# Will this change to a Trainium2 kernel pass its check?

The kernel runs 3 model parts in a row (gte, moonl, ernie) on the 8 cores of one Trainium2 chip. It is written with Tile and Bass and kept as a source tree under src/, which a build step joins into one file. The check builds it, runs it in the instruction-level simulator with the race detector on, and compares the outputs with a reference. The source before the change passes.

## The change

~~~diff
--- a/src/common/ffn.py
+++ b/src/common/ffn.py
@@ -2,7 +2,7 @@
 from src.common.mm import accumulate, cost
 LEAST = -44.0
 def buffers(lane, n, first, last):
-    return [(f"{lane}_ff_{x}{i}", (128, n), F32, first, last) for x, n in (("act", n), ("gate", 256)) for i in range(2)]
+    return [(f"{lane}_ff_{x}{i}", (128, n), F32, first, last) for x in ("act", "gate") for i in range(2)]
 def gelu_gate(cx, lane, gate, up, out):
     rows, n = gate.shape
     act = cx.new(f"{lane}_ff_act{cx.turn(lane + 'act', 2)}")[:rows, :n]
--- /dev/null
+++ b/src/common/gated.py
@@ -0,0 +1,55 @@
+from src.common.ctx import ACT, ALU
+from src.common.ffn import LEAST
+class Counter:
+    def __init__(self, engine, sem):
+        self.engine, self.sem, self.count = engine, sem, 0
+    def after(self, *waits):
+        for sem, value in waits:
+            self.engine.wait_ge(sem, value)
+        return self.engine
+    def did(self, instruction):
+        instruction.then_inc(self.sem, 1)
+        self.count += 1
+        return self.sem, self.count
+def gelu(pe, act, dve, m, gate, work, idle):
+    mark = act.did(act.after((pe, 2 * m + 1), *idle).activation(work[0], gate, ACT.Gelu_apprx_tanh))
+    return mark, mark, work[0]
+def silu(pe, act, dve, m, gate, work, idle):
+    g, e = work
+    free = dve.did(dve.after((pe, 2 * m + 1), *idle).tensor_scalar(g, gate, LEAST, None, ALU.max))
+    mark = act.did(act.after(free).activation(e, g, ACT.Exp, scale=-1.0))
+    mark = act.did(act.after(mark).activation(e, e, ACT.Ln, bias=1.0))
+    mark = act.did(act.after(mark).activation(e, e, ACT.Exp, scale=-1.0))
+    return free, mark, (g, e)
+def run(cx, tiles, n, wg, wu, rhs, hid, kind, works, reads):
+    nc, pipe = cx.nc, cx.pipe
+    banks = [cx.banks.get(b) for b in ("fa", "fa", "att", "att")]
+    act, dve = Counter(nc.scalar, pipe.act), Counter(nc.vector, pipe.dve)
+    done = {}
+    with cx.tc.tile_critical(name="hidden", done=done):
+        free, ready = {}, {}
+        def product(m):
+            mark, value = ready.pop(m)
+            rows = tiles[m]
+            if isinstance(value, tuple):
+                mark = dve.did(dve.after(mark).tensor_tensor(value[0], value[0], value[1], ALU.mult))
+                value = value[0]
+            up = banks[2 + m % 2][:rows, :n]
+            free["up", m] = dve.did(dve.after(mark, (pipe.pe, 2 * m + 2)).tensor_tensor(hid[:rows, m, :], value, up, ALU.mult))
+        for m, rows in enumerate(tiles):
+            for which, weights, bank in (("gate", wg, banks[m % 2]), ("up", wu, banks[2 + m % 2])):
+                if (which, m - 2) in free:
+                    nc.tensor.wait_ge(*free[which, m - 2])
+                for i, (lhsT, x) in enumerate(zip(weights(m), rhs)):
+                    step = nc.tensor.matmul(bank[:rows, :n], lhsT=lhsT, rhs=x, start=i == 0, stop=i == len(rhs) - 1)
+                step.then_inc(pipe.pe, 1)
+                if which == "gate":
+                    work = [t[:rows, :n] for t in works[m % 2]]
+                    free["gate", m], *ready_m = kind(pipe.pe, act, dve, m, banks[m % 2][:rows, :n], work, [free["up", m - 2]] if m > 1 else [])
+                    ready[m] = tuple(ready_m)
+                    if m:
+                        product(m - 1)
+        product(len(tiles) - 1)
+        used = banks + [hid] + [t for pair in works for t in pair]
+        done.update({(pipe.pe, 2 * len(tiles)): reads, (act.sem, act.count): used, (dve.sem, dve.count): used})
+
--- a/src/gte/ffn.py
+++ b/src/gte/ffn.py
@@ -1,4 +1,4 @@
-from src.common import ffn, mm, weights
+from src.common import ffn, gated, mm, weights
 from src.common.ctx import ACT
 from src.common.rsqrt import TABLES
 from src.gte.config import CHUNK, FF
@@ -10,7 +10,14 @@
     by_k = lambda w: lambda m: [w(k)[:, mm.column(m)] for k in range(6)]
     if c == 0:
         nc.scalar.preload_act_table(ACT.Gelu_apprx_tanh)
-    yield from ffn.hidden(cx, s, FF, CHUNK, by_k(wg), by_k(wu), [x[:, :, k, :] for k in range(6)], hid, ffn.gelu_gate)
+    args = by_k(wg), by_k(wu), [x[:, :, k, :] for k in range(6)]
+    if c == 0:
+        works = [[cx.new(f"a_ff_act{i}")] for i in range(2)]
+        reads = [cx.t(f"g_w{n}{i}") for n in "gu" for i in range(2)] + [cx.t("g_xga")]
+        gated.run(cx, FF, CHUNK, *args, hid, gated.gelu, works, reads)
+        yield 6 * mm.cost(CHUNK, 6), 0.8
+    else:
+        yield from ffn.hidden(cx, s, FF, CHUNK, *args, hid, ffn.gelu_gate)
     if c == 1:
         nc.scalar.preload_act_table_set(TABLES)
         cx.arena.passed.add("gelu")
--- a/src/moonl/ffn.py
+++ b/src/moonl/ffn.py
@@ -1,4 +1,4 @@
-from src.common import ffn, mm, weights
+from src.common import ffn, gated, mm, weights
 from src.moonl.config import CHUNK, FF
 def run(cx, c):
     nc, s = cx.nc, "ab"[c]
@@ -6,7 +6,14 @@
     hid, part = cx.t(f"m_hid{s}"), cx.t(f"m_part{s}")
     x = cx.t(f"m_h2g{s}")[:].rearrange("p r (k t) -> p r k t", k=8)
     by_k = lambda w: lambda m: [w(k)[:, m * 128 : m * 128 + FF[m]] for k in range(8)]
-    yield from ffn.hidden(cx, s, FF, CHUNK, by_k(wg), by_k(wu), [x[:, :, k, :] for k in range(8)], hid, ffn.silu_gate)
+    args = by_k(wg), by_k(wu), [x[:, :, k, :] for k in range(8)]
+    if c == 0:
+        works = [[cx.new(f"a_ff_{x}{i}") for x in ("gate", "act")] for i in range(2)]
+        reads = [cx.t(f"m_w{n}{i}") for n in "gu" for i in range(2)] + [cx.t("m_h2ga")]
+        gated.run(cx, FF, CHUNK, *args, hid, gated.silu, works, reads)
+        yield 6 * mm.cost(CHUNK, 8), 0.8
+    else:
+        yield from ffn.hidden(cx, s, FF, CHUNK, *args, hid, ffn.silu_gate)
     yield from ffn.down(cx, s, 8, FF, CHUNK, cx.t("m_wd0"), hid, part)
     yield 0.0, 0.5 + cx.xch.scatter(f"m_partg{s}", part[:].rearrange("p r k t -> p r (k t)"))
 
~~~

## Review

The change moves the chunk 0 hidden products of gte and moonl into a critical section with hand-made semaphore waits. src/common/ffn.py holds the code the change replaces. How do hidden, gelu_gate and silu_gate use banks, tiles and dimensions before the change?

~~~text
$ cat -n src/common/ffn.py | sed -n '1,47p'
1	from src.common.ctx import ACT, ALU, F32
2	from src.common.mm import accumulate, cost
3	LEAST = -44.0
4	def buffers(lane, n, first, last):
5	    return [(f"{lane}_ff_{x}{i}", (128, n), F32, first, last) for x, n in (("act", n), ("gate", 256)) for i in range(2)]
6	def gelu_gate(cx, lane, gate, up, out):
7	    rows, n = gate.shape
8	    act = cx.new(f"{lane}_ff_act{cx.turn(lane + 'act', 2)}")[:rows, :n]
9	    cx.nc.scalar.activation(act, gate, ACT.Gelu_apprx_tanh)
10	    yield
11	    cx.nc.vector.tensor_tensor(out, act, up(), ALU.mult)
12	def silu_gate(cx, lane, gate, up, out):
13	    nc = cx.nc
14	    rows, n = gate.shape
15	    i = cx.turn(lane + "act", 2)
16	    g, e = (cx.new(f"{lane}_ff_{x}{i}")[:rows, :n] for x in ("gate", "act"))
17	    nc.vector.tensor_scalar(g, gate, LEAST, None, ALU.max)
18	    nc.scalar.activation(e, g, ACT.Exp, scale=-1.0)
19	    nc.scalar.activation(e, e, ACT.Ln, bias=1.0)
20	    nc.scalar.activation(e, e, ACT.Exp, scale=-1.0)
21	    nc.vector.tensor_tensor(g, g, e, ALU.mult)
22	    yield
23	    nc.vector.tensor_tensor(out, g, up(), ALU.mult)
24	def hidden(cx, lane, tiles, n, wg, wu, rhs, hid, gate):
25	    for m, rows in enumerate(tiles):
26	        pg = cx.banks.get("f" + lane)
27	        accumulate(cx, pg[:rows, :n], list(zip(wg(m), rhs)))
28	        pu = []
29	        rest = gate(cx, lane, pg[:rows, :n], lambda: pu[0][:rows, :n], hid[:rows, m, :])
30	        next(rest)
31	        yield cost(n, len(rhs)), 0.0
32	        pu.append(cx.banks.get("f" + lane))
33	        accumulate(cx, pu[0][:rows, :n], list(zip(wu(m), rhs)))
34	        next(rest, None)
35	        yield cost(n, len(rhs)), 0.0 if m < len(tiles) - 1 else 0.8
36	def down(cx, lane, outs, tiles, n, weights, hid, part):
37	    put = lambda m, sums: (part[:, :, m, :], sums.rearrange("p (r t) -> p r t", r=8))
38	    groups = [[(weights[:rows, k, m * 128 : m * 128 + 128], hid[:rows, k, :]) for k, rows in enumerate(tiles)] for m in range(outs)]
39	    if lane == "a":
40	        cx.pipe.run("down", groups, ("fa", "fa", "att", "att"), n, put, [weights, hid], part)
41	        yield outs * cost(n, len(tiles)), 0.0
42	        return
43	    for m, pairs in enumerate(groups):
44	        ps = cx.banks.get("f" + lane)
45	        accumulate(cx, ps[:, :n], pairs)
46	        (cx.nc.scalar.copy if m % 2 else cx.nc.vector.tensor_copy)(*put(m, ps[:, :n]))
47	        yield cost(n, len(tiles)), 0.0
~~~

The new module takes cx.pipe and reads its semaphores as pipe.pe, pipe.act and pipe.dve. Where does src/main.py, the entry, create the pipe?

~~~text
$ cat -n src/main.py | sed -n '1,35p'
1	from src.common.arena import Arena
2	from src.common.banks import Banks
3	from src.common.ctx import BF, Ctx
4	from src.common.exchange import Exchange
5	from src.common.pipeline import Pipeline
6	from src.common.stream import Stream
7	from src import schedule
8	ALL8, PAIR4 = ("core_a", "core_b", "hbm"), ("core_a", "core_b")
9	def input_shard_spec():
10	    spec = {}
11	    for n in "qkv":
12	        spec[f"gte_w_{n}"] = (None, PAIR4)
13	        spec[f"gte_b_{n}"] = (PAIR4,)
14	    for layer in ("gte", "moonl", "ernie"):
15	        spec[f"{layer}_w_gate"] = spec[f"{layer}_w_up"] = (None, ALL8)
16	        spec[f"{layer}_w_down"] = (ALL8, None)
17	    spec["moonl_w_q"] = spec["moonl_w_lift"] = (None, ALL8)
18	    spec["ernie_w_q"] = spec["ernie_w_k"] = spec["ernie_w_v"] = (None, "hbm")
19	    spec["ernie_w_o"] = ("hbm", None)
20	    spec["ernie_k_past"] = spec["ernie_v_past"] = (PAIR4, "hbm", None, None)
21	    return spec
22	def tile_stack_gte_moonl_ernie_kernel(tc, ins, outs):
23	    cx = Ctx(tc, ins, outs)
24	    cx.arena, cx.stream, cx.pipe, cx.vec = Arena(schedule.TIMES), Stream(cx), Pipeline(cx), schedule.VECTORS
25	    cx.arena.add(schedule.buffers())
26	    cx.arena.solve()
27	    with tc.tile_pool(name="arena", bufs=1) as cx.arena.live, tc.psum_pool(name="banks", bufs=1) as psum:
28	        cx.banks = Banks(psum)
29	        dest = {}
30	        for name, (shape, dtype, last) in schedule.messages().items():
31	            buffer = cx.t(name) if last else tc.nc.dram_tensor(name, list(shape), dtype)
32	            dest[name] = buffer[:, :, :]
33	        cx.xch = Exchange(cx, dest)
34	        with cx.xch.open() as cx.xch.handle, tc.manual_schedule():
35	            schedule.run(cx)
~~~

src/common/ffn.py shows that gate and up shared banks under one key per lane, and main.py builds Pipeline(cx). How does the pipeline's own critical section handle pe, act and dve counts and done?

~~~text
$ cat -n src/common/pipeline.py | sed -n '1,24p'
1	class Pipeline:
2	    def __init__(self, cx):
3	        self.cx = cx
4	        self.pe, self.act, self.dve = (cx.tc.alloc_semaphore(f"pipe_{n}") for n in ("pe", "act", "dve"))
5	    def run(self, name, groups, banks, columns, put, reads, out):
6	        nc, last = self.cx.nc, len(groups) - 1
7	        tiles = [self.cx.banks.get(bank) for bank in banks]
8	        copiers = ((nc.vector.tensor_copy, nc.vector, self.dve), (nc.scalar.copy, nc.scalar, self.act))
9	        turns = [m % 2 for m in range(last + 1)]
10	        done = {(self.pe, last + 1): list(reads)}
11	        for side, (_, _, sem) in enumerate(copiers):
12	            done[sem, turns.count(side)] = tiles + [out]
13	        with self.cx.tc.tile_critical(name=name, done=done):
14	            for m, pairs in enumerate(groups):
15	                ps = tiles[m % len(tiles)][:, :columns]
16	                behind = m - len(tiles)
17	                if behind >= 0:
18	                    nc.tensor.wait_ge(copiers[turns[behind]][2], turns[: behind + 1].count(turns[behind]))
19	                for i, (lhsT, rhs) in enumerate(pairs):
20	                    step = nc.tensor.matmul(ps, lhsT=lhsT, rhs=rhs, start=i == 0, stop=i == len(pairs) - 1)
21	                step.then_inc(self.pe, 1)
22	                copy, engine, sem = copiers[turns[m]]
23	                engine.wait_ge(self.pe, m + 1)
24	                copy(*put(m, ps)).then_inc(sem, 1)
~~~

main.py adds schedule.buffers() to an Arena and solves it before any tile exists. How does arena.py place tiles by lifetime, and how does it handle changed sizes?

~~~text
$ cat -n src/common/arena.py | sed -n '1,41p'
1	from math import prod
2	from src.common.ctx import F32, I32
3	LIMIT = 212_832
4	REST = 1.0
5	class Arena:
6	    def __init__(self, times):
7	        self.times, self.specs, self.offsets, self.passed = times, {}, {}, set()
8	    def add(self, rows):
9	        for name, shape, dtype, first, last in rows:
10	            begin, end = self.times[first][0], self.times[last][1]
11	            assert name not in self.specs and begin <= end, name
12	            size = prod(shape[1:]) * (4 if dtype in (F32, I32) else 2)
13	            self.specs[name] = (list(shape), dtype, begin, end, -(-size // 32) * 32, last)
14	    def apart(self, a, b):
15	        (_, _, f, l, _, _), (_, _, g, m, _, _) = self.specs[a], self.specs[b]
16	        return l + REST < g or m + REST < f
17	    def solve(self):
18	        size, span = (lambda n: self.specs[n][4]), (lambda n: self.specs[n][3] - self.specs[n][2])
19	        keys = [lambda n, a=a: (-size(n) * (span(n) + a), -size(n)) for a in (1, 5, 20, 60, 200)]
20	        keys += [lambda n: (-span(n), -size(n)), lambda n: (self.specs[n][2], -span(n)), lambda n: (-self.specs[n][3], -span(n))]
21	        self.top, self.offsets = min((self.fit(sorted(self.specs, key=key)) for key in keys), key=lambda fit: fit[0])
22	        assert self.top <= LIMIT, f"the plan needs {self.top} bytes of {LIMIT}"
23	    def fit(self, names):
24	        offsets = {}
25	        for name in names:
26	            size, spot = self.specs[name][4], 0
27	            for lo, hi in sorted((at, at + self.specs[o][4]) for o, at in offsets.items() if not self.apart(o, name)):
28	                if spot + size <= lo:
29	                    break
30	                spot = max(spot, hi)
31	            offsets[name] = spot
32	        return max(offsets[n] + self.specs[n][4] for n in names), offsets
33	    def before(self, name):
34	        lo, hi, first = self.offsets[name], self.offsets[name] + self.specs[name][4], self.specs[name][2]
35	        return [o for o, s in self.specs.items() if s[3] < first and self.offsets[o] < hi and lo < self.offsets[o] + s[4]]
36	    def holders(self, name):
37	        return [o for o in self.before(name) if self.specs[o][5] not in self.passed]
38	    def tile(self, name):
39	        assert not self.holders(name), f"{name} begins while its bytes hold {self.holders(name)}"
40	        shape, dtype = self.specs[name][:2]
41	        return self.live.tile(shape, dtype, name=name, tag=name, offset=self.offsets[name])
~~~

main.py calls schedule.run after the arena is solved. How does schedule.py order the three models, and what lifetimes and buffers does it give?

~~~text
$ cat -n src/schedule.py | sed -n '1,80p'
1	from src.common import consts
2	from src.common.vectors import Vectors
3	from src.common.rsqrt import TABLES
4	from src.common.weave import chain, weave
5	from src.gte import attn as g_attn, ffn as g_ffn, front as g_front, loads as g_loads, oproj as g_oproj, out as g_out, plan as g_plan
6	from src.moonl import attn as m_attn, ffn as m_ffn, latent as m_latent, loads as m_loads, oproj as m_oproj, out as m_out, plan as m_plan, prep as m_prep, qkv as m_qkv
7	from src.ernie import attn as e_attn, cache as e_cache, ffn as e_ffn, loads as e_loads, oproj as e_oproj, out as e_out, plan as e_plan, prep as e_prep, qkv as e_qkv
8	TIMES = {
9	    "boot": (-16, -16), "g_front": (-14, -2), "prep": (22, 46), "columns": (22, 57.5), "g_att": (0, 23.4),
10	    "go_a": (12.9, 32), "go_b": (21.4, 39.7), "gf_a": (30, 51.7), "gf_b": (37.7, 61.4), "gl_a": (49.7, 67.7),
11	    "gl_b": (59.5, 81.3), "mq_a": (65.7, 71.4), "mt_a": (69.4, 76.3), "mo_a": (74.3, 89), "mq_b": (79.3, 85),
12	    "mt_b": (83, 99), "rows_a": (87, 91.5), "mf_a": (89.5, 107.1), "mo_b": (97, 112.8), "mu_a": (105.1, 114),
13	    "rows_b": (110.8, 120.1), "eq": (117.6, 134.6), "mf_b": (118.1, 139.1), "ea": (132.6, 144), "mu_b": (140.8, 151.5),
14	    "eo": (142, 152.5), "ef": (150.5, 155.6), "eu": (153.6, 163.5), "cache": (50, 92)}
15	BUFFERS = (g_plan.buffers, m_plan.buffers, e_plan.buffers)
16	MESSAGES = (g_plan.messages, m_plan.messages, e_plan.messages)
17	VECTORS = Vectors((
18	    ("g_g_a", 6), ("g_b_a", 6), ("g_g_m", 6), ("g_b_m", 6),
19	    ("m_g_a", 8), ("m_g_c", 2), ("m_g_m", 8), ("e_g_a", 8), ("e_g_m", 8)))
20	NAMES = {"g": "gte", "m": "moonl", "e": "ernie"}
21	def messages():
22	    return {n: m for plan in MESSAGES for n, m in plan().items()}
23	def buffers():
24	    rows = list(consts.BUFFERS) + VECTORS.buffers
25	    for plan in BUFFERS:
26	        rows += plan()
27	    return rows + [(n, shape, dtype, "boot", last) for n, (shape, dtype, last) in messages().items() if last]
28	def boot(cx):
29	    cx.pid = cx.nc.vector.partition_id()
30	    g_loads.boot(cx)
31	    cx.nc.scalar.preload_act_table_set(TABLES)
32	    consts.build(cx)
33	    VECTORS.load(cx, lambda name: cx.ins[f"{NAMES[name[0]]}_{name[2:]}"])
34	    m_loads.tables(cx)
35	    e_loads.early(cx)
36	    g_loads.weights(cx)
37	    g_loads.ffn_weights(cx)
38	    m_loads.early(cx)
39	    for b in range(3):
40	        e_loads.keys(cx, b)
41	    m_loads.weights(cx)
42	    for b in range(3, 6):
43	        e_loads.keys(cx, b)
44	    e_loads.weights(cx, "q", "k", "v")
45	    e_loads.values(cx)
46	    e_loads.weights(cx, "o", "gate", "up", "down")
47	def lane(cx, c):
48	    s, stage = "ab"[c], cx.stage
49	    yield from stage("go_" + s, g_oproj.run(cx, c))
50	    yield from stage("gf_" + s, g_ffn.run(cx, c))
51	    cx.stream.held = True
52	    yield from cx.after("gelu")
53	    yield from stage("gl_" + s, g_out.run(cx, c), m_latent.run(cx, c))
54	    yield from stage("mq_" + s, m_qkv.run(cx, c))
55	    yield from stage("mt_" + s, m_attn.run(cx, c))
56	    yield from stage("mo_" + s, m_oproj.run(cx, c))
57	    cx.stream.held = False
58	    yield from stage("rows_" + s, *([g_out.store(cx, 0), g_out.store(cx, 1)] if c == 0 else [cx.after("mu_a"), m_out.store(cx, 0)]))
59	    yield from stage("mf_" + s, m_ffn.run(cx, c))
60	def rows(cx):
61	    yield from cx.after("mf_b")
62	    yield from cx.stage("mu_b", m_out.run(cx, 1), cx.after("e_part"), m_out.store(cx, 1))
63	def keep_warm(cx, rank, gap):
64	    if gap > 2.5:
65	        ps = cx.banks.get("fb" if rank == 1 else "fa")
66	        for _ in range(int(min(gap, 6.0) * 0.4 / 0.107)):
67	            cx.nc.tensor.matmul(ps[:, :128], lhsT=cx.ones[:], rhs=cx.ones[:], start=True, stop=True)
68	def ernie(cx):
69	    yield from cx.after("mu_a")
70	    yield from cx.stage("eq", e_qkv.run(cx))
71	    yield from cx.stage("ea", e_attn.run(cx))
72	    yield from cx.stage("eo", e_oproj.run(cx), cx.mark("e_part"), e_oproj.join(cx))
73	    yield from cx.stage("ef", e_ffn.run(cx))
74	    yield from cx.stage("eu", e_out.run(cx))
75	def run(cx):
76	    def after(now):
77	        cx.clock = now
78	        cx.stream.pump()
79	        if not cx.stream.queue:
80	            cx.store()
~~~

Those files showed that pipeline.py waits on absolute counts of the same pe, act and dve semaphores, and that arena.py packs by size and lifetime. Hazards to settle: gate buffer width; memory placement; shared semaphore counts. schedule.py shows that gf and mf run in lane stages. How does gte/plan.py define the buffers, their first and last stages, and g_wg or g_wu?

~~~text
$ cat -n src/gte/plan.py | sed -n '1,54p'
1	from src.common import ffn, norms, weights
2	from src.common.ctx import BF, F32
3	LANES = "ab"
4	def buffers():
5	    rows = [(f"g_w{n}", (128, 6, 192), BF, "boot", "g_att" if n == "v" else "g_front") for n in "qkv"]
6	    rows += [(f"g_x{i}", (128, 768), BF, "boot", "g_front") for i in range(5)]
7	    rows += [
8	        ("g_brow", (1, 3, 192), BF, "boot", "g_front"),
9	        ("g_bcol", (128, 3), F32, "boot", "g_att"),
10	        ("g_bkeep", (128, 2), F32, "boot", "g_att"),
11	        ("g_xT", (128, 6, 2, 8, 40), BF, "boot", "g_att"),
12	        ("g_xoT", (128, 6, 80), BF, "boot", "go_b"),
13	        ("g_wo0", (128, 4, 768), BF, "boot", "go_b"),
14	        ("g_wo1", (128, 4, 768), BF, "boot", "go_b"),
15	        ("g_v", (128, 5, 2, 66), BF, "boot", "g_att"),
16	        ("g_qown", (128, 640), BF, "boot", "g_att"),
17	        ("g_qshared", (128, 320), BF, "boot", "g_att"),
18	        ("g_krot", (128, 640), BF, "g_front", "g_att"),
19	        ("g_keep", (128, 2), F32, "boot", "g_att"),
20	        ("g_parity", (128, 3), F32, "boot", "g_front"),
21	    ]
22	    for n, k, m, per in (("g", 6, 384, 3), ("u", 6, 384, 3), ("d", 3, 768, 3)):
23	        rows += weights.buffers(f"g_w{n}", k, m, per, "boot", "gf_b")
24	    for n in ("cos", "sin"):
25	        rows += [(f"g_{n}", (128, 5, 32), BF, "boot", "g_front"), (f"g_tm{n}", (128, 5, 2, 2, 32), BF, "boot", "g_front"),
26	                 (f"g_tab{n}", (128, 1, 2, 8, 40), BF, "boot", "g_front")]
27	    for n in "qk":
28	        rows += [(f"g_{n}{x}", (128, 640), BF, "g_front", "g_front") for x in ("plain", "sin", "cos")]
29	    rows += [(f"g_p{i}", (128, 5, 320), BF, "g_att", "g_att") for i in range(3)] + [(f"g_recip{i}", (128, 3), F32, "g_att", "g_att") for i in range(3)]
30	    rows += [(f"g_nrm{s}", (128, 3, 128), BF, "g_att", "g_att") for s in LANES]
31	    rows += [(f"g_diag{i}", (128, 128), BF, "g_att", "g_att") for i in range(8)]
32	    rows += [(f"att_top{i}", (128, 1), F32, "g_att", "mt_b") for i in range(4)]
33	    for s in LANES:
34	        rows += [
35	            (f"g_mix{s}", (128, 8, 40), BF, "g_att", "g_att"),
36	            (f"g_r{s}", (128, 6, 40), F32, f"go_{s}", f"go_{s}"),
37	            (f"g_r2{s}", (128, 6, 40), F32, f"gl_{s}", f"gl_{s}"),
38	            (f"g_x1f{s}", (128, 6, 40), F32, f"go_{s}", f"gl_{s}"),
39	            (f"g_x1{s}", (128, 6, 40), BF, f"go_{s}", f"go_{s}"),
40	            (f"g_hid{s}", (128, 3, 320), BF, f"gf_{s}", f"gf_{s}"),
41	            (f"g_part{s}", (128, 8, 6, 40), BF, f"gf_{s}", f"gf_{s}"),
42	            (f"g_y{s}", (128, 6, 40), BF, f"gl_{s}", "mo_b"),
43	            (f"g_rows{s}", (40, 768), BF, "rows_a", "rows_a"),
44	        ]
45	        rows += norms.buffers(s, 8, 40, "go_a", "eu") + ffn.buffers(s, 320, "gf_a", "eu")
46	    return rows
47	def messages():
48	    m = {}
49	    for s in LANES:
50	        m[f"g_mixg{s}"] = ((128, 8, 40), BF, f"go_{s}")
51	        m[f"g_xg{s}"] = ((128, 8, 240), BF, f"gf_{s}")
52	        m[f"g_partg{s}"] = ((128, 8, 240), BF, f"gl_{s}")
53	        m[f"g_rowsg{s}"] = ((8, 40, 768), BF, None)
54	    return m
~~~

gte/plan.py is the companion of moonl/plan.py, which the silu half of the change depends on. Which buffers does moonl/plan.py give for m_h2ga, m_wg, m_wu and m_hida, and when do they end?

~~~text
$ cat -n src/moonl/plan.py | sed -n '1,52p'
1	from src.common import weights
2	from src.common.ctx import BF, F32
3	def buffers():
4	    rows = [
5	        ("m_wkv", (128, 8, 288), BF, "boot", "gl_b"),
6	        ("m_wq", (128, 8, 192), BF, "boot", "columns"),
7	        ("m_wl", (128, 2, 256), BF, "boot", "columns"),
8	        ("m_wqr", (128, 2, 8, 128), BF, "gf_b", "mq_b"),
9	        ("m_wkr", (128, 2, 8, 4, 32), BF, "gf_b", "gl_b"),
10	        ("m_wlr", (128, 2, 2, 128), BF, "gf_b", "mq_b"),
11	        ("m_v", (128, 4, 2, 66), BF, "prep", "mt_b"),
12	    ]
13	    for n, k, m, per, last in (("o", 8, 1024, 2, "mo_b"), ("g", 8, 352, 4, "mf_b"), ("u", 8, 352, 4, "mf_b"), ("d", 3, 1024, 3, "mf_b")):
14	        rows += weights.buffers(f"m_w{n}", k, m, per, "gf_a", last)
15	    for n in ("cos", "sin"):
16	        rows += [(f"m_{n}", (128, 4, 16), BF, "boot", "prep"), (f"m_tm{n}", (128, 4, 4, 2, 16), BF, "prep", "prep"),
17	                 (f"m_all{n}", (128, 512), BF, "prep", "prep"), (f"m_tabo{n}", (128, 64), BF, "prep", "gl_b")]
18	    for h in range(2):
19	        rows += [(f"m_tab{h}", (128, 512), BF, "prep", "mq_b"), (f"m_k{h}", (128, 512), BF, "mq_a", "mt_b")]
20	        for c, s in enumerate("ab"):
21	            rows += [(f"m_p{h}{c}", (128, 4, 256), BF, "mt_" + s, "mt_" + s), (f"m_q{h}{c}", (128, 256), BF, "mq_" + s, "mt_" + s)]
22	            rows += [(f"m_diag{h}{2 * c + i}", (128, 128), BF, "mt_" + s, "mt_" + s) for i in range(2)]
23	    for s in "ab":
24	        rows += [
25	            (f"m_h{s}", (128, 8, 32), BF, f"gl_{s}", f"gl_{s}"),
26	            (f"m_lat{s}", (128, 2, 32), F32, f"gl_{s}", f"gl_{s}"),
27	            (f"m_ka{s}", (128, 32), F32, f"gl_{s}", f"gl_{s}"),
28	            (f"m_kb{s}", (128, 32), F32, f"gl_{s}", f"gl_{s}"),
29	            (f"m_l{s}", (128, 3, 32), BF, f"gl_{s}", f"gl_{s}"),
30	            (f"m_latT{s}", (128, 2, 256), BF, f"mq_{s}", f"mq_{s}"),
31	            (f"m_mix{s}", (128, 8, 32), BF, f"mt_{s}", f"mt_{s}"),
32	            (f"m_nrm{s}", (128, 2, 128), BF, f"mt_{s}", f"mt_{s}"),
33	            (f"m_recip0{s}", (128, 2), F32, f"mt_{s}", f"mt_{s}"),
34	            (f"m_recip1{s}", (128, 2), F32, f"mt_{s}", f"mt_{s}"),
35	            (f"m_x2{s}", (128, 8, 32), F32, f"mo_{s}", f"mu_{s}"),
36	            (f"m_h2{s}", (128, 8, 32), BF, f"mo_{s}", f"mo_{s}"),
37	            (f"m_hid{s}", (128, 3, 256), BF, f"mf_{s}", f"mf_{s}"),
38	            (f"m_part{s}", (128, 8, 8, 32), BF, f"mf_{s}", f"mf_{s}"),
39	            (f"m_y{s}", (128, 8, 32), BF, f"mu_{s}", "mu_b"),
40	            (f"m_rows{s}", (32, 1024), BF, "rows_b" if s == "a" else "mu_b", "mu_b"),
41	        ]
42	    return rows
43	def messages():
44	    m = {}
45	    for s in "ab":
46	        m[f"m_hg{s}"] = ((128, 8, 256), BF, f"mq_{s}")
47	        m[f"m_lg{s}"] = ((128, 8, 96), BF, f"mq_{s}")
48	        m[f"m_mixg{s}"] = ((128, 8, 32), BF, f"mo_{s}")
49	        m[f"m_h2g{s}"] = ((128, 8, 256), BF, f"mf_{s}")
50	        m[f"m_partg{s}"] = ((128, 8, 256), BF, f"mu_{s}")
51	        m[f"m_rowsg{s}"] = ((8, 32, 1024), BF, None)
52	    return m
~~~

pipeline.py passed done to tile_critical, with absolute waits that assume counts starting at zero. Where do the pages define tile_critical and the meaning of done?

~~~text
$ grep -rnE tile_critical docs
(library or docs, not printed)
~~~

The plans showed one buffers call per lane at n 320 through eu, and m_h2ga as a message. The docs search pointed to programming-models/02-tile.md lines 86 to 140. What do done, entry waits and semaphore counts mean there?

~~~text
$ cat -n docs/trainium-docs/programming-models/02-tile.md | sed -n '110,178p'
(library or docs, not printed)
~~~

The pages say done counts start at each entry. What remains open is memory: four gate tiles grow by 256 bytes each from gf_a to eu. Which ernie buffers are live then, and how large are they?

~~~text
$ cat -n src/ernie/plan.py | sed -n '1,42p'
1	from src.common import weights
2	from src.common.ctx import BF, F32
3	def buffers():
4	    rows = [(f"e_kc{i}", (128, 11, 128), BF, "go_b" if i < 3 else "gf_b", "cache") for i in range(6)]
5	    rows += [(f"e_vc{i}", (128, 11, 128), BF, "gl_a", "ea") for i in range(6)]
6	    for n, k, m, per, first, last in (("q", 8, 1024, 2, "mt_b", "eq"), ("k", 8, 128, 8, "mt_b", "eq"), ("v", 8, 128, 8, "mt_b", "eq"),
7	                                      ("o", 8, 1024, 2, "mf_a", "eo"), ("g", 8, 384, 4, "mf_a", "ef"), ("u", 8, 384, 4, "mf_a", "ef"),
8	                                      ("d", 3, 1024, 3, "mf_a", "ef")):
9	        rows += weights.buffers(f"e_w{n}", k, m, per, first, last)
10	    rows += [
11	        ("e_kT", (128, 6, 11, 128), BF, "cache", "ea"),
12	        ("e_cs", (1, 2, 64), BF, "boot", "prep"),
13	        ("e_rep", (1, 2, 64, 2), BF, "prep", "prep"),
14	        ("e_tr", (128, 2), F32, "prep", "prep"),
15	        ("e_turn", (128, 64, 2), BF, "prep", "eq"),
16	        ("e_swap", (128, 64, 2), BF, "prep", "prep"),
17	        ("e_mask", (6, 6, 8), BF, "prep", "ea"),
18	        ("e_y1", (128, 8, 24), BF, "mu_a", "mu_a"),
19	        ("e_xo", (128, 8, 6), BF, "eq", "eq"),
20	        ("e_ho", (128, 8, 6), BF, "eq", "eq"),
21	        ("e_qk", (128, 54), BF, "eq", "eq"),
22	        ("e_q", (128, 6, 8), BF, "eq", "ea"),
23	        ("e_kn", (128, 6), BF, "eq", "ea"),
24	        ("e_vn", (6, 128), BF, "eq", "ea"),
25	        ("e_top", (128, 2, 48), F32, "ea", "ea"),
26	        ("e_mx", (48, 1), F32, "ea", "ea"),
27	        ("e_diag", (48, 48), BF, "ea", "ea"),
28	        ("e_p", (128, 11, 48), BF, "ea", "ea"),
29	        ("e_pn", (6, 48), BF, "ea", "ea"),
30	        ("e_rz", (128, 48), F32, "ea", "ea"),
31	        ("e_mix", (128, 6, 8), BF, "ea", "eo"),
32	        ("e_part", (128, 48), F32, "eo", "eo"),
33	        ("e_x2", (128, 8, 24), F32, "eo", "eu"),
34	        ("e_h2", (128, 8, 24), BF, "eo", "ef"),
35	        ("e_hid", (128, 3, 24), BF, "ef", "ef"),
36	        ("e_last", (128, 192), BF, "ef", "ef"),
37	        ("e_y", (128, 8, 24), BF, "eu", "eu"),
38	        ("e_rows", (24, 1024), BF, "eu", "eu"),
39	    ]
40	    return rows
41	def messages():
42	    return {"e_xg": ((128, 8, 192), BF, "eo"), "e_og": ((128, 8, 48), F32, "eo"), "e_yg": ((128, 8, 192), BF, "eu")}
~~~

The ernie rows put e_kc, e_vc, e_kT and the ernie weights beside the m_w tiles near 50 and 89.5, close to LIMIT 212832. Which sizes do norms.buffers, consts.BUFFERS and Vectors.buffers in src/common give for the same sum, and how long do they live?

~~~text
$ grep -rnE '\(128|BUFFERS|def buffers|F32, |BF, "|return \[|"boot"|"eu"|KT|SEQS' src/common
src/common/mm.py:11:    return [(a, min(a + 512, n)) for a in range(0, n, 512)]
src/common/arena.py:2:from src.common.ctx import F32, I32
src/common/arena.py:12:            size = prod(shape[1:]) * (4 if dtype in (F32, I32) else 2)
src/common/arena.py:35:        return [o for o, s in self.specs.items() if s[3] < first and self.offsets[o] < hi and lo < self.offsets[o] + s[4]]
src/common/arena.py:37:        return [o for o in self.before(name) if self.specs[o][5] not in self.passed]
src/common/stream.py:46:        return [(dst, src)]
src/common/stream.py:47:    return [(dst[:, k], src[:, k]) for k in range(dst.shape[1])]
src/common/consts.py:4:BUFFERS = [(n, (128, 128), d, "boot", "eu") for n, d in (
src/common/consts.py:6:BUFFERS += [("eps5", (128, 1), F32, "boot", "eu"), ("eps6", (128, 1), F32, "boot", "eu")]
src/common/consts.py:9:    for name, _, _, _, _ in BUFFERS:
src/common/vectors.py:9:        self.buffers = [("vec_rows", (n, 128), BF, "boot", "g_att"), ("vec_cols", (128, n), F32, "boot", "eu")]
src/common/weights.py:3:def buffers(name, k, m, per, first, last):
src/common/weights.py:5:    return [(f"{name}{i}", (128, min(per, k - i * per), m), BF, first, last) for i in range(-(-k // per))]
src/common/ffn.py:4:def buffers(lane, n, first, last):
src/common/ffn.py:5:    return [(f"{lane}_ff_{x}{i}", (128, n), F32, first, last) for x, n in (("act", n), ("gate", 256)) for i in range(2)]
src/common/rsqrt.py:1:from src.common.ctx import ACT, ALU, F32, I32
src/common/rsqrt.py:5:def buffers(lane, n, first, last):
src/common/rsqrt.py:6:    return [(f"{lane}_rs_{x}", (128, n), F32, first, last) for x in "lyt"]
src/common/norms.py:3:def buffers(lane, k, n, first, last):
src/common/norms.py:5:        (f"{lane}_n_c", (128, k, n), F32, first, last), (f"{lane}_n_sq", (128, k, n), BF, first, last),
src/common/norms.py:6:        (f"{lane}_n_r", (128, k, n), BF, first, last)]
src/common/norms.py:51:    rstd = on_act(cx, lane, n, ss, 1.0 / (128 * len(index)), eps)
~~~

The search showed lines 4 and 6 of consts.py, but not line 5. How many constant tiles live from boot to eu?

~~~text
$ cat -n src/common/consts.py | sed -n '1,22p'
1	from concourse.masks import make_identity
2	from src.common.ctx import ALU, BF, F32
3	NEG = -1.0e30
4	BUFFERS = [(n, (128, 128), d, "boot", "eu") for n, d in (
5	    ("ident_f", F32), ("ident", BF), ("ones", BF), ("mask_q", BF), ("mask_k", BF), ("swap32", BF))]
6	BUFFERS += [("eps5", (128, 1), F32, "boot", "eu"), ("eps6", (128, 1), F32, "boot", "eu")]
7	def build(cx):
8	    nc = cx.nc
9	    for name, _, _, _, _ in BUFFERS:
10	        setattr(cx, name, cx.t(name))
11	    make_identity(nc, cx.ident_f[:])
12	    nc.vector.tensor_copy(cx.ident[:], cx.ident_f[:])
13	    nc.vector.memset(cx.ones[:], 1.0)
14	    nc.gpsimd.memset(cx.eps5[:], 1e-5)
15	    nc.gpsimd.memset(cx.eps6[:], 1e-6)
16	    halves = lambda t: t[:].rearrange("p (h s c) -> p h s c", h=2, s=2)
17	    for s in range(2):
18	        nc.vector.tensor_copy(halves(cx.swap32)[:, :, s, :], halves(cx.ident)[:, :, 1 - s, :])
19	    for mask, sign in ((cx.mask_q, 1), (cx.mask_k, -1)):
20	        nc.gpsimd.memset(mask[:], 0.0)
21	        nc.gpsimd.affine_select(out=mask[:], in_=mask[:], compare_op=ALU.is_ge, fill=NEG, base=0,
22	                                pattern=[[-sign, 128]], channel_multiplier=sign)
~~~

The search and consts.py gave constants of 1792 plus 64 bytes and norm scratch of 3040 bytes a lane, so the sum of live tiles at 50 is about 206304 after the change, against LIMIT 212832. The packing was followed by hand with one of the eight keys and is not proven. Does the check build the plan, and do the section's counts and waits hold?

## Verdict

1. The change moves lane a's hidden products of gte and moonl into a tile_critical section with done, adds att banks, and widens four gate tiles from 256 to 320 floats.
2. Before, Tile ordered each access. Inside the section, the waits between its instructions are written by hand: through Counter on ACT and DVE, and with nc.tensor.wait_ge on PE.
3. Banks: gate m waits for the reader of gate m-2; up m waits for the product of m-2. Work tiles: the first writer at m=2 waits for that product, and silu's Exp follows through free. Each Exp and Ln waits for the one before; products wait for the last mark and for pe 2m+2.
4. Counts: pe reaches 6, as listed; act and dve list their own totals. For semaphores listed in done=, the Tile page counts values from each entry and delays the body's increments until the count of the section before has been reached, which covers pipeline.py's down.
5. Weights split into indexes 0 and 1, so reads is complete.
6. Memory weighs most: tiles live at 50 sum to about 205280 bytes, plus 4 x 256 is 206304, below LIMIT 212832. Packing by hand with the key a=60 ends near 211000, so it likely fits. This, and the holders assertion under new offsets, stay open.

Forecast: passes.

## The check

~~~text
tile_stack_gte_moonl_ernie.py: 48 modules, 1520 lines
Relative error of output 0 in the simulator: 3.766e-03
Relative error of output 1 in the simulator: 6.464e-03
Relative error of output 2 in the simulator: 7.943e-03
1 passed
~~~

## What the pass rests on

The check passed, so the plan fits and the section's counts hold. The safety rests on the waits in src/common/gated.py that free a bank or work tile for m-2. How do the pages describe what the race detector compares?

~~~text
$ grep -rnE 'RaceCondition|SemaphoreRace|race detector|vector clock|happens-before' docs
(library or docs, not printed)
~~~

src/ now holds src/common/gated.py as the change printed it. Do the lines that wait on free and issue the matmuls occur once each?

~~~text
$ cat -n src/common/gated.py | sed -n '14,55p'
14	def gelu(pe, act, dve, m, gate, work, idle):
15	    mark = act.did(act.after((pe, 2 * m + 1), *idle).activation(work[0], gate, ACT.Gelu_apprx_tanh))
16	    return mark, mark, work[0]
17	def silu(pe, act, dve, m, gate, work, idle):
18	    g, e = work
19	    free = dve.did(dve.after((pe, 2 * m + 1), *idle).tensor_scalar(g, gate, LEAST, None, ALU.max))
20	    mark = act.did(act.after(free).activation(e, g, ACT.Exp, scale=-1.0))
21	    mark = act.did(act.after(mark).activation(e, e, ACT.Ln, bias=1.0))
22	    mark = act.did(act.after(mark).activation(e, e, ACT.Exp, scale=-1.0))
23	    return free, mark, (g, e)
24	def run(cx, tiles, n, wg, wu, rhs, hid, kind, works, reads):
25	    nc, pipe = cx.nc, cx.pipe
26	    banks = [cx.banks.get(b) for b in ("fa", "fa", "att", "att")]
27	    act, dve = Counter(nc.scalar, pipe.act), Counter(nc.vector, pipe.dve)
28	    done = {}
29	    with cx.tc.tile_critical(name="hidden", done=done):
30	        free, ready = {}, {}
31	        def product(m):
32	            mark, value = ready.pop(m)
33	            rows = tiles[m]
34	            if isinstance(value, tuple):
35	                mark = dve.did(dve.after(mark).tensor_tensor(value[0], value[0], value[1], ALU.mult))
36	                value = value[0]
37	            up = banks[2 + m % 2][:rows, :n]
38	            free["up", m] = dve.did(dve.after(mark, (pipe.pe, 2 * m + 2)).tensor_tensor(hid[:rows, m, :], value, up, ALU.mult))
39	        for m, rows in enumerate(tiles):
40	            for which, weights, bank in (("gate", wg, banks[m % 2]), ("up", wu, banks[2 + m % 2])):
41	                if (which, m - 2) in free:
42	                    nc.tensor.wait_ge(*free[which, m - 2])
43	                for i, (lhsT, x) in enumerate(zip(weights(m), rhs)):
44	                    step = nc.tensor.matmul(bank[:rows, :n], lhsT=lhsT, rhs=x, start=i == 0, stop=i == len(rhs) - 1)
45	                step.then_inc(pipe.pe, 1)
46	                if which == "gate":
47	                    work = [t[:rows, :n] for t in works[m % 2]]
48	                    free["gate", m], *ready_m = kind(pipe.pe, act, dve, m, banks[m % 2][:rows, :n], work, [free["up", m - 2]] if m > 1 else [])
49	                    ready[m] = tuple(ready_m)
50	                    if m:
51	                        product(m - 1)
52	        product(len(tiles) - 1)
53	        used = banks + [hid] + [t for pair in works for t in pair]
54	        done.update({(pipe.pe, 2 * len(tiles)): reads, (act.sem, act.count): used, (dve.sem, dve.count): used})
~~~

The search pointed to docs/trainium-docs/memories/02-psum.md line 206: if two engines access the same bank in the same 32-partition quadrant and nothing orders them, the race detector reports it, whichever bytes they touch. Lines 41 and 42 of src/common/gated.py occur once and hold the only wait that the section's code puts on PE. Does the check still accept the kernel when those two lines are gone?

Lines 41 and 42 make PE wait before the third gate and up products, which reuse the bank of m-2, until the ACT or DVE reader of that bank has finished. Tile adds no waits between the section's own instructions, and the section's code gives PE no other wait on ACT or DVE. Without them the m=2 matmuls write bank m % 2 or 2 + m % 2 with nothing ordering them behind the Gelu, tensor_scalar or final tensor_tensor that reads the same bank.

~~~diff
--- a/src/common/gated.py
+++ b/src/common/gated.py
@@ -38,8 +38,6 @@
             free["up", m] = dve.did(dve.after(mark, (pipe.pe, 2 * m + 2)).tensor_tensor(hid[:rows, m, :], value, up, ALU.mult))
         for m, rows in enumerate(tiles):
             for which, weights, bank in (("gate", wg, banks[m % 2]), ("up", wu, banks[2 + m % 2])):
-                if (which, m - 2) in free:
-                    nc.tensor.wait_ge(*free[which, m - 2])
                 for i, (lhsT, x) in enumerate(zip(weights(m), rhs)):
                     step = nc.tensor.matmul(bank[:rows, :n], lhsT=lhsT, rhs=x, start=i == 0, stop=i == len(rhs) - 1)
                 step.then_inc(pipe.pe, 1)
~~~

Data race: the build likely accepts it, then the simulator's race detector should report PE matmuls unordered with an ACT or DVE read of one PSUM bank, as PsumBankConflict or RaceCondition, first in the gte section.

~~~text
tile_stack_gte_moonl_ernie.py: 48 modules, 1518 lines
E   concourse.bass_interp.WorkerRaceCondition: Worker process crashed during simulation: 1 (exit code 1), 2 (exit code 1), 3 (exit code 1), 4 (exit code 1), 5 (exit code 1), 6 (exit code 1), 7 (exit code 1), 8 (exit code 1)
E   Worker 1 raised bass_rust.PsumBankConflict: PSUM bank conflict (core 0): PE WRITE(ps0_1070) and the earlier Activation READ(ps0_1070) both use PSUM bank 0, partitions 0-31, and nothing orders them: the earlier instruction is Activation instruction #41 and engine PE is only synchronized with Activation instructions through #40. Two engines may not access one 2048-byte PSUM bank within the same 32-partition quadrant at the same time, reads included and whether or not their bytes overlap (here partitions 0-127 on Activation and 0-127 on PE): the bank is one single-ported RAM per partition and the hardware does not arbitrate. On trn2 the NEFF runs to completion and NRT reports TRAINIUM_NC_ERROR_TYPE_PSUM_COLLISION (NRT_EXEC_COMPLETED_WITH_ERR, code 1004), a colliding read can return corrupted data and a colliding Activation or DVE write is mostly dropped; measured for every pairing of a PE write, an Activation read or write and a DVE read or write in one block, clean across quadrants and across banks. Order the two with a semaphore wait, or put them on different banks. (neuron-cc's s
E   Prior Instruction I-1083 : ACT Activation wait:S[pipe_pe]>=1 out=[dt.float32@a_ff_act0_1068_set:[[320, 128], [1, 320]]] in=[dt.float32@ps0_1070_set:[[512, 128], [1, 320]], 0, 1, 0] func=ActivationFunctionType.Gelu_apprx_tanh  update:S[pipe_act]++1 layer=timed_kernel
E   Current Instruction I-1107 :  PE Matmult out=[dt.float32@ps0_1070_set:[[512, 128], [1, 320]]] in=[dt.bfloat16@g_xga_101_set:[[1920, 128], [240, 8], [1, 40]], dt.bfloat16@g_wg0_259_set+256:[[1152, 128], [1, 128]]] start_tensor_calc=True stop_tensor_calc=False tile_size=(128, 128) tile_position=(0, 0)  layer=timed_kernel
E   Prior READ AP: PhysicalAccessPattern(ap=[[512, 128], [1, 320]], offset=0, dtype=dt.float32, dynamic_ap_info=None, memref='ps0_1070', memsetref='ps0_1070_set', shape_register=None, bass_ap=None)
E   Current WRITE AP: PhysicalAccessPattern(ap=[[512, 128], [1, 320]], offset=0, dtype=dt.float32, dynamic_ap_info=None, memref='ps0_1070', memsetref='ps0_1070_set', shape_register=None, bass_ap=None)
E   Prior Instruction Traceback:
E     File "test_sim_stack_gte_moonl_ernie.py", line 1161, in test_tile_stack_gte_moonl_ernie
E       _rtest()
E     File "test_sim_stack_gte_moonl_ernie.py", line 867, in test_tile_stack_gte_moonl_ernie
E       _ret = tile_stack_gte_moonl_ernie_kernel(tc, ins, outs)
E     File "src/main.py:35, in tile_stack_gte_moonl_ernie_kernel
E       schedule__run(cx)
E     File "src/schedule.py:88, in schedule__run
E       common_weave__weave([
E     File "src/common/weave.py:17, in common_weave__weave
E       step = next(lane, None)
E     File "src/common/weave.py:30, in common_weave__chain
E       yield from stage
E     File "src/schedule.py:50, in schedule__lane
E       yield from stage("gf_" + s, gte_ffn__run(cx, c))
E     File "src/common/ctx.py:27, in stage
E       yield from part
E     File "src/gte/ffn.py:17, in gte_ffn__run
E       common_gated__run(cx, gte_config__FF, gte_config__CHUNK, *args, hid, common_gated__gelu, works, reads)
E     File "src/common/gated.py:46, in common_gated__run
E       free["gate", m], *ready_m = kind(pipe.pe, act, dve, m, banks[m % 2][:rows, :n], work, [free["up", m - 2]] if m > 1 else [])
E     File "src/common/gated.py:15, in common_gated__gelu
E       mark = act.did(act.after((pe, 2 * m + 1), *idle).activation(work[0], gate, common_ctx__ACT.Gelu_apprx_tanh))
E   Current Instruction Traceback:
E     File "test_sim_stack_gte_moonl_ernie.py", line 1161, in test_tile_stack_gte_moonl_ernie
E       _rtest()
E     File "test_sim_stack_gte_moonl_ernie.py", line 867, in test_tile_stack_gte_moonl_ernie
E       _ret = tile_stack_gte_moonl_ernie_kernel(tc, ins, outs)
E     File "src/main.py:35, in tile_stack_gte_moonl_ernie_kernel
E       schedule__run(cx)
E     File "src/schedule.py:88, in schedule__run
E       common_weave__weave([
E     File "src/common/weave.py:17, in common_weave__weave
E       step = next(lane, None)
...
E       common_gated__run(cx, gte_config__FF, gte_config__CHUNK, *args, hid, common_gated__gelu, works, reads)
E     File "src/common/gated.py:42, in common_gated__run
E       step = nc.tensor.matmul(bank[:rows, :n], lhsT=lhsT, rhs=x, start=i == 0, stop=i == len(rhs) - 1)
E   (The other workers' errors are in this exception's `raised`, and on stderr.)
1 failed
~~~

## Why

In the changed kernel, lines 41 and 42 of src/common/gated.py make PE wait, before the third gate and up products, for the count recorded in free for m-2. In the gte section, the third gate product reuses bank ps0, and its wait is on pipe_act, which the first Gelu increments. Without both lines, the run ended in PsumBankConflict: the PE write to ps0 was not ordered behind that Gelu's read. The message printed for worker 1 concerns this gate bank, so the run does not isolate the up wait or the moonl section. The pass also shows that the wider gate tiles met the LIMIT assertion in src/common/arena.py, but not by what margin. In these runs, reusing a PSUM bank held where the new matmul was ordered behind the bank's earlier reader, and failed where that order was removed.

Read before the verdict: src/common/ffn.py:1-47, src/main.py:1-35, src/common/pipeline.py:1-24, src/common/arena.py:1-41, src/schedule.py:1-80, src/gte/plan.py:1-54, src/moonl/plan.py:1-52, docs/trainium-docs/programming-models/02-tile.md:110-178, src/ernie/plan.py:1-42, src/common/consts.py:1-22.
